# Will this change to a Trainium2 kernel pass its check?

The kernel runs 3 model parts in a row (persimmon, moonl, qwen317) on the 8 cores of one Trainium2 chip. It is written with Tile and Bass and kept as a source tree under src/, which a build step joins into one file. The check builds it, runs it in the instruction-level simulator with the race detector on, and compares the outputs with a reference. The source before the change passes.

## The change

~~~diff
--- a/src/common/attend.py
+++ b/src/common/attend.py
@@ -23,7 +23,7 @@
     def __init__(self, job, view):
         m = job.mem
         self.job, self.view = job, view
-        self.score_banks = Ring([m.banks[0:2], m.banks[2:4]])
+        self.score_pairs, self.score_banks = Ring([m.banks[0:2], m.banks[2:4]]), m.ring(*view.score_banks)
         self.flip_banks, self.mix_bank = m.ring(4, 5), m.banks[6]
         self.out_banks, self.late_banks = m.ring(7), m.ring(7, 0, 1, 2, 3)
         self.third_banks = m.ring(3)
@@ -59,8 +59,9 @@
             yield self.output(self.late_banks)
     def scores(self, u):
         job, pe = self.job, self.job.pe
-        banks = self.score_banks.next()
-        u.pair, u.banks = banks[0].pair, banks if u.keys > 512 else banks[:1]
+        u.banks = self.score_pairs.next() if u.keys > 512 else [self.score_banks.next()]
+        u.pair = u.banks[0].pair
+        u.s = u.pair[:, : u.keys] if u.keys > 512 else u.banks[0].f32[:, : u.keys]
         job.touch(u.pair, job.mem.table16, *self.view.operands[0])
         hold(pe, *(b.free for b in u.banks), *self.view.score_marks(u.tile))
         for start in range(0, u.keys, 512):
@@ -68,14 +69,14 @@
             terms = self.view.score_terms(u.head, u.tile, slice(start, stop))
             for j, (q, k) in enumerate(terms):
                 ends = stop < u.keys and j == len(terms) - 1
-                pe.matmul(u.pair[:, start:stop], q, k, start=j == 0, stop=ends)
-        u.scored = job.P.tick(pe.matmul(u.pair[:, u.keys - 128 : u.keys], job.ident, job.causal, start=False, stop=True))
+                pe.matmul(u.s[:, start:stop], q, k, start=j == 0, stop=ends)
+        u.scored = job.P.tick(pe.matmul(u.s[:, u.keys - 128 : u.keys], job.ident, job.causal, start=False, stop=True))
     def soften(self, u):
         job = self.job
         u.probs, room = self.probs.next(), self.rooms.next()
         top, u.total = room[:, 0:1], room[:, 1:2]
         job.touch(u.pair, self.room, u.probs.t)
-        u.p, s = u.probs.t[:, : u.keys], u.pair[:, : u.keys]
+        u.p, s = u.probs.t[:, : u.keys], u.s
         hold(job.dve, u.scored)
         maxed = job.V.tick(job.dve.tensor_reduce(top, s, AX.X, Op.max, negate=True))
         hold(job.act, maxed, u.probs.free)
--- a/src/moonl/attention.py
+++ b/src/moonl/attention.py
@@ -5,6 +5,7 @@
 class View:
     prefix, heads, chunks, chunks_a_step = "m_", HEADS, 3, 3
     dve_copies = maximum_last = True
+    score_banks = 0, 1, 2
     def __init__(self, job, marks):
         self.job, self.mem, self.marks = job, job.mem, marks
         m = job.mem
--- a/src/persimmon/attention.py
+++ b/src/persimmon/attention.py
@@ -3,6 +3,7 @@
 class View:
     prefix, heads, chunks, chunks_a_step = "p_", HEADS, 4, 1
     dve_copies = False
+    score_banks = 0, 2
     maximum_last = False
     def __init__(self, job):
         self.job, self.mem = job, job.mem
--- a/src/persimmon/middle.py
+++ b/src/persimmon/middle.py
@@ -8,7 +8,7 @@
 def blocks_of(ap, n):
     return ap[:, : BLOCKS * n].rearrange("p (k r) -> p k r", k=BLOCKS)
 def sum_columns(job, group, banks):
-    m, act, dve, tiles = job.mem, job.act, job.dve, GROUPS[group]
+    m, act, tiles = job.mem, job.act, GROUPS[group]
     half, first, width = tiles[0] // 3, RUN * (tiles[0] % 3), RUN * len(tiles) * BLOCKS
     rows, received, res = getattr(m, f"rows{half}"), [getattr(m, f"recv{t}") for t in tiles], getattr(m, f"resP{group}")
     job.touch(rows, res, m.sumsP)
@@ -20,17 +20,19 @@
     hold(act, full)
     for i, bank in enumerate(banks):
         cut = slice(share * i, share * i + share)
-        copied = job.A.tick(act.activation(m.sumsP[:, cut], bank.f32[:, :share], Act.Copy))
-    hold(dve, copied)
-    for i, bank in enumerate(banks):
-        bank.free = job.V.tick(dve.tensor_copy(flat[:, share * i : share * i + share], bank.f32[:, :share]))
-    return copied, bank.free
-def center(job, group, summed, bank):
-    m, act, dve, n, (copied, kept) = job.mem, job.act, job.dve, RUN * len(GROUPS[group]), summed
-    res, sums, centered = getattr(m, f"resP{group}"), blocks_of(m.sumsP, n), blocks_of(m.centeredP, n)
-    job.touch(res, m.sumsP, m.centeredP, m.squaresP, m.scaledP, m.vec_cols, bank.pair)
-    full = totals(job, lambda k: sums[:, k, :], BLOCKS, n, bank, copied)
-    hold(dve, full, kept)
+        act.activation(m.sumsP[:, cut], bank.f32[:, :share], Act.Copy)
+        bank.free = job.A.tick(act.activation(flat[:, cut], bank.f32[:, :share], Act.Copy))
+    return bank.free
+def mean(job, group, copied, bank):
+    m, n = job.mem, RUN * len(GROUPS[group])
+    sums = blocks_of(m.sumsP, n)
+    job.touch(m.sumsP)
+    return copied, totals(job, lambda k: sums[:, k, :], BLOCKS, n, bank, copied), bank
+def center(job, group, totalled):
+    m, act, dve, n, (copied, full, bank) = job.mem, job.act, job.dve, RUN * len(GROUPS[group]), totalled
+    res, centered = getattr(m, f"resP{group}"), blocks_of(m.centeredP, n)
+    job.touch(res, m.centeredP, m.squaresP, m.scaledP, m.vec_cols, bank.pair)
+    hold(dve, full, copied)
     mean = over_blocks(bank.f32[:, :n], BLOCKS)
     bank.free = job.V.tick(dve.scalar_tensor_tensor(centered, mean, -1.0 / WIDTH, res[:], Op.mult, Op.add))
     hold(act, bank.free)
--- a/src/persimmon/program.py
+++ b/src/persimmon/program.py
@@ -57,12 +57,13 @@
         with job.section():
             summed = middle.sum_columns(job, group, [m.banks[5]])
             advance(steps, 1)
-            centered = middle.center(job, group, summed, m.banks[4])
+            totalled = middle.mean(job, group, summed, m.banks[4])
             advance(steps, 1)
-            rooted = middle.root(job, group, centered, m.banks[5])
+            centered = middle.center(job, group, totalled)
             advance(steps, 1)
+            rooted = middle.root(job, group, centered, m.banks[4])
+            rows = tile(t)
             normed = middle.norm(job, group, rooted)
-            rows = tile(t)
         x.scatter(received[t][:], rows[:])
         x.gather(getattr(m, f"gathered{group}")[:], normed[:])
     with job.section():
@@ -74,7 +75,7 @@
         up.blocks(0, range(0, 4))
         summed = middle.sum_columns(job, 2, m.banks[6:8])
         up.blocks(0, range(4, 5))
-        centered = middle.center(job, 2, summed, m.banks[4])
+        centered = middle.center(job, 2, middle.mean(job, 2, summed, m.banks[4]))
         up.blocks(0, range(5, 6))
         normed = middle.norm(job, 2, middle.root(job, 2, centered, m.banks[5]))
     x.gather(m.gathered2[:, :, :8], normed[:, :8])
~~~

## Review

The diff gives score tiles of at most 512 keys a new ring, score_banks, beside score_pairs over the same four banks. This read of src/common/attend.py, the first file in the diff, asks which instructions set and wait on the free mark of a bank, and in which order scores, soften, flips and outputs are issued.

~~~text
$ cat -n src/common/attend.py | sed -n '1,80p'
1	from concourse import mybir
2	from src.common.arena import BF16, F32
3	from src.common.order import Ring, Slot, hold
4	Op, Act = mybir.AluOpType, mybir.ActivationFunctionType
5	AX = mybir.AxisListType
6	def place(mem, prefix, at, phases):
7	    for i in range(2):
8	        mem.place(f"{prefix}probs{i}", (128, 768), BF16, at + 1536 * i, phases)
9	        mem.place(f"{prefix}probsT{i}", (128, 768), BF16, at + 3072 + 1536 * i, phases)
10	        mem.place(f"{prefix}mixT{i}", (128, 256), BF16, at + 6144 + 512 * i, phases)
11	    mem.place(f"{prefix}soft_room", (128, 8), F32, at + 7168, phases)
12	def advance(steps, n):
13	    for _ in range(n):
14	        assert next(steps) is None
15	def finish(steps):
16	    while (done := next(steps)) is None:
17	        pass
18	    return done
19	class Unit:
20	    def __init__(self, tile, head):
21	        self.tile, self.head, self.keys = tile, head, 128 * (tile + 1)
22	class Attention:
23	    def __init__(self, job, view):
24	        m = job.mem
25	        self.job, self.view = job, view
26	        self.score_banks = Ring([m.banks[0:2], m.banks[2:4]])
27	        self.flip_banks, self.mix_bank = m.ring(4, 5), m.banks[6]
28	        self.out_banks, self.late_banks = m.ring(7), m.ring(7, 0, 1, 2, 3)
29	        self.third_banks = m.ring(3)
30	        pair = lambda name: Ring([Slot(getattr(m, f"{view.prefix}{name}{i}")) for i in range(2)])
31	        self.probs, self.flips, self.mixes = pair("probs"), pair("probsT"), pair("mixT")
32	        self.room = getattr(m, f"{view.prefix}soft_room")
33	        self.rooms = Ring([self.room[:, 2 * i : 2 * i + 2] for i in range(4)])
34	        self.chunks, self.copies = [], []
35	    def tiles(self, tiles, send):
36	        units = [Unit(t, h) for t in tiles for h in range(self.view.heads)]
37	        n = len(units)
38	        last = self.view.maximum_last
39	        for i in range(-2, n + 1):
40	            if i + 2 < n:
41	                self.scores(units[i + 2])
42	            if 0 <= i + 1 < n and not last:
43	                self.soften(units[i + 1])
44	            done = [self.output(self.out_banks)] if len(self.chunks) > 1 and self.view.chunks_a_step > 1 else []
45	            if 0 <= i < n:
46	                self.flip(units[i])
47	            if i >= 1:
48	                self.mix(units[i - 1])
49	            if 0 <= i + 1 < n and last:
50	                self.soften(units[i + 1])
51	            if self.chunks:
52	                done.append(self.output(self.out_banks))
53	            if self.chunks and self.view.chunks_a_step > 2:
54	                done.append(self.output(self.third_banks if i > 3 else self.out_banks))
55	            if i >= 1 and units[i - 1].head == self.view.heads - 1:
56	                self.collect(units[i - 1], send())
57	            yield done[-1] if done else None
58	        while self.chunks:
59	            yield self.output(self.late_banks)
60	    def scores(self, u):
61	        job, pe = self.job, self.job.pe
62	        banks = self.score_banks.next()
63	        u.pair, u.banks = banks[0].pair, banks if u.keys > 512 else banks[:1]
64	        job.touch(u.pair, job.mem.table16, *self.view.operands[0])
65	        hold(pe, *(b.free for b in u.banks), *self.view.score_marks(u.tile))
66	        for start in range(0, u.keys, 512):
67	            stop = min(start + 512, u.keys)
68	            terms = self.view.score_terms(u.head, u.tile, slice(start, stop))
69	            for j, (q, k) in enumerate(terms):
70	                ends = stop < u.keys and j == len(terms) - 1
71	                pe.matmul(u.pair[:, start:stop], q, k, start=j == 0, stop=ends)
72	        u.scored = job.P.tick(pe.matmul(u.pair[:, u.keys - 128 : u.keys], job.ident, job.causal, start=False, stop=True))
73	    def soften(self, u):
74	        job = self.job
75	        u.probs, room = self.probs.next(), self.rooms.next()
76	        top, u.total = room[:, 0:1], room[:, 1:2]
77	        job.touch(u.pair, self.room, u.probs.t)
78	        u.p, s = u.probs.t[:, : u.keys], u.pair[:, : u.keys]
79	        hold(job.dve, u.scored)
80	        maxed = job.V.tick(job.dve.tensor_reduce(top, s, AX.X, Op.max, negate=True))
~~~

Lines 62-65 take the next pair, keep both banks above 512 keys and else the first alone, and hold the PE on the free marks of the banks kept and on score_marks; the setter of free was not in the part returned, which ended at line 80. The order of issue is in lines 39-57. For i > 3, and with more than two chunks a step, line 54 sends an output to third_banks, bank 3 by line 29. Continuing from the cut: where are free marks set, and on what ground do flip, mix, output and collect write banks?

~~~text
$ cat -n src/common/attend.py | sed -n '80,159p'
80	        maxed = job.V.tick(job.dve.tensor_reduce(top, s, AX.X, Op.max, negate=True))
81	        hold(job.act, maxed, u.probs.free)
82	        u.exped = job.A.tick(job.act.activation(u.p, s, Act.Exp, bias=top, accum_out=u.total))
83	        for bank in u.banks:
84	            bank.free = u.exped
85	    def flip(self, u):
86	        job, dve, pe = self.job, self.job.dve, self.job.pe
87	        hold(dve, u.exped)
88	        inverted = job.V.tick(dve.reciprocal(u.total, u.total))
89	        hold(dve, inverted)
90	        ready = job.V.tick(dve.tensor_scalar(u.p, u.p, u.total, None, Op.mult))
91	        u.bank = self.flip_banks.next()
92	        job.touch(u.bank.pair, self.room, u.probs.t, job.mem.table16)
93	        hold(pe, ready, u.bank.free)
94	        for k in range(u.tile + 1):
95	            cut = slice(128 * k, 128 * k + 128)
96	            last = pe.transpose(u.bank.b16[:, cut], u.p[:, cut], job.ident)
97	        u.probs.free = u.turned = job.P.tick(last)
98	    def mix(self, u):
99	        job, pe, view = self.job, self.job.pe, self.view
100	        u.flips = self.flips.next()
101	        job.touch(u.flips.t, self.mix_bank.pair, u.bank.pair, *view.operands[1])
102	        hold(job.dve, u.turned, u.flips.free)
103	        u.bank.free = job.V.tick(job.dve.tensor_copy(u.flips.t[:, : u.keys], u.bank.b16[:, : u.keys]))
104	        hold(pe, u.bank.free, *view.value_marks(u.tile))
105	        if u.head == 0:
106	            hold(pe, self.mix_bank.free)
107	        rows, cols = view.mix_place(u.head)
108	        for k in range(u.tile + 1):
109	            flipped = u.flips.t[:, 128 * k : 128 * k + 128]
110	            last = pe.matmul(self.mix_bank.f32[rows, cols], view.values(u.head, k), flipped, start=k == 0, stop=k == u.tile)
111	        u.flips.free = u.mixed = job.P.tick(last)
112	    def collect(self, u, out):
113	        job, slot = self.job, self.mixes.next()
114	        job.touch(slot.t, self.mix_bank.pair)
115	        hold(job.act, u.mixed, slot.free)
116	        self.mix_bank.free = job.A.tick(job.act.activation(slot.t[:], self.mix_bank.f32[:, :256], Act.Copy))
117	        self.chunks = [(u.tile, slot, self.mix_bank.free, out, n) for n in range(self.view.chunks)]
118	    def output(self, banks):
119	        job, pe, view = self.job, self.job.pe, self.view
120	        tile, slot, mixed, out, n = self.chunks.pop(0)
121	        bank, cut = banks.next(), slice(512 * n, 512 * n + 512)
122	        job.touch(bank.pair, slot.t, out, *view.operands[2])
123	        hold(pe, mixed, bank.free, *view.out_marks)
124	        for k in range(2):
125	            last = pe.matmul(bank.f32, slot.t[:, 128 * k : 128 * k + 128], view.out_weights(k, cut), start=k == 0, stop=k == 1)
126	        slot.free = self.read = job.P.tick(last)
127	        if (banks is self.late_banks or view.dve_copies) and n % 2:
128	            hold(job.dve, slot.free)
129	            bank.free = job.V.tick(job.dve.tensor_copy(out[:, cut], bank.f32))
130	        else:
131	            hold(job.act, slot.free)
132	            bank.free = job.A.tick(job.act.activation(out[:, cut], bank.f32, Act.Copy))
133	        self.copies.append(bank.free)
134	        if n == view.chunks - 1:
135	            copies, self.copies = self.copies, []
136	            return tile, out, copies
~~~

Those lines answer both: line 84, in soften, sets the free marks of a unit's score banks, and lines 40-43 and 49-50 put soften after the next unit's scores. Hazard one: a pair and a single bank of consecutive units overlap on a stale free. Hazard two: outputs through bank 3 or late_banks meeting pending scores. From the name tiles at line 35: in which order do programs feed tiles, and with what heads?

~~~text
$ grep -rnE '\.tiles\(|Attention\(|HEADS\b.*=|heads, chunks|late_banks|third_banks|score_banks|def (ring|touch|hold|section|tick|totals|over_blocks|root|norm)\b|^class (Ring|Slot|Bank)|maximum_last|middle\.|sumsP|centeredP|resP|banks\[' src
src/ending.py:9:    banks, flip_bank = m.ring(0, 1, 2, 3), m.banks[4]
src/ending.py:13:        return [prepare.flip_keys(job, pair, m.banks[i]) for pair, i in zip(pairs, numbers)]
src/ending.py:24:        summed = middle.sum_columns(job, 1, m.banks[6])
src/ending.py:26:        rooted = middle.root(job, summed, m.banks[4])
src/ending.py:27:        middle.token_residual(job, m.ring(5, 6, 7))
src/ending.py:28:        own = middle.norm(job, rooted)
src/ending.py:38:        summed = middle.sum_columns(job, 2, m.banks[6])
src/ending.py:43:        rooted = middle.root(job, summed, m.banks[7])
src/ending.py:46:        own = middle.norm(job, rooted)
src/ending.py:60:        enter.columns(job, m.recv5, m.banks[6])
src/ending.py:63:        enter.measure(job, m.banks[7])
src/ending.py:64:        project.project(job, m.banks[5])
src/ending.py:68:        early = [tail.columns_out(job, g, m.banks[6 + g]) for g in range(2)]
src/ending.py:74:        scored = attend.scores(job, m.banks[5])
src/ending.py:75:        softened = attend.soften(job, m.banks[5], scored)
src/ending.py:82:        mixed = attend.values(job, m.banks[5])
src/ending.py:83:        sent = tail.columns_out(job, 2, m.banks[6])
src/ending.py:89:        sent = tail.columns_out(job, 3, m.banks[7])
src/ending.py:93:        rows.turn(0, m.banks[0:2])
src/ending.py:94:        rows.turn(1, m.banks[2:4])
src/ending.py:99:            rows.turn(g, m.banks[2 * g - 4 : 2 * g - 2])
src/handover.py:8:    marks = [tail.columns_out(job, tiles, m.banks[6 + i]) for i, tiles in enumerate((((0, 1), (2,)), ((3, 4),))[half])]
src/handover.py:29:        own, normed = enter.norm(job, 0, squared, m.banks[5])
src/handover.py:37:        ready = enter.latent(job, 0, own, normed, m.banks[6])
src/handover.py:39:        lat = enter.flip_latent(job, 0, ready, m.banks[7])
src/handover.py:48:        own, normed = enter.norm(job, 1, squared, m.banks[5])
src/handover.py:51:        project.turn_tables(job, m.banks[4], [lowered])
src/handover.py:53:        ready = enter.latent(job, 1, own, normed, m.banks[6])
src/handover.py:57:        lat = enter.flip_latent(job, 1, ready, m.banks[7])
src/handover.py:65:    steps = attention.begin(job, projection.marks).tiles(ORDER, job.send_rows)
src/handover.py:69:        last = tail.columns_out(job, (5,), m.banks[4])
src/handover.py:70:        tail.rows_out(job, 0, job.xT_marks[0], [m.banks[5], m.banks[7]])
src/handover.py:71:        job.rows1_marks = tail.rows_out(job, 1, last, [m.banks[6], m.banks[4]])
src/moonl/config.py:2:HEADS, PLAIN, TURNED, VALUE = 2, 128, 64, 128
src/moonl/mlp.py:27:            banks[0].free = job.A.tick(act.activation(slot.t[:, :width], banks[0].f32[:, :width], Act.Silu))
src/moonl/mlp.py:28:            hold(dve, fulls[1], banks[0].free)
src/moonl/mlp.py:32:            up = banks[1].f32[:, :width].rearrange("p (r t i) -> p r t i", **order)
src/moonl/mlp.py:33:            banks[1].free = slot.free = job.V.tick(dve.tensor_tensor(out, gate, up, Op.mult))
src/moonl/enter.py:19:def norm(job, half, squared, bank):
src/moonl/attention.py:6:    prefix, heads, chunks, chunks_a_step = "m_", HEADS, 3, 3
(113 lines in all)
~~~

The 40 lines shown of 113 gave two heads for moonl (src/moonl/config.py line 2) and one feeding of tiles in ORDER at src/handover.py line 65; persimmon's feeding was cut off. The diff edits src/persimmon/program.py around sum_columns. This read asks in which tile order persimmon's attention runs, and which banks sum_columns, mean, center and root share with its steps.

~~~text
$ cat -n src/persimmon/program.py | sed -n '1,80p'
1	from src.common.attend import advance, finish
2	from src.common.warm import keep
3	from src.persimmon import attention, middle, mlp, tail
4	from src.persimmon.opening import Opening
5	def opening(job, vectors):
6	    m, x, waiting = job.mem, job.exchange, []
7	    def step():
8	        done = next(steps)
9	        if done:
10	            job.result([done[1]], done[2])
11	            waiting.append(done[:2])
12	    with x.block([m.first1[:]], sends=1):
13	        with job.section():
14	            first = Opening(job)
15	        x.gather(m.first1[:], m.firstT1[:])
16	    with job.section():
17	        first.projections(vectors)
18	        steps = attention.begin(job).tiles(range(6), job.send_rows)
19	        advance(steps, 2)
20	        for t in (3, 4, 5):
21	            for i in range(4):
22	                first.quarter(t, i)
23	                step()
24	                if i == 0:
25	                    first.flip(t - 2, 7)
26	                    first.measure(t - 1)
27	                if i == 1:
28	                    first.finish(t - 1)
29	            first.begin(t)
30	        step()
31	        keep(job, job.mem.banks[5], 3)
32	        first.flip(4, 7)
33	        first.measure(5)
34	        step()
35	        keep(job, job.mem.banks[4], 3)
36	        step()
37	        keep(job, job.mem.banks[5], 3)
38	        first.finish(5)
39	        step()
40	        keep(job, job.mem.banks[4], 3)
41	        first.flip(5, 7)
42	        first.close()
43	    return first.own, steps, waiting
44	def attention_and_up(job, own, steps, waiting, begun, raised):
45	    m, x, job.own_marks = job.mem, job.exchange, own
46	    received = m.numbered("recv", range(6))
47	    def tile(t):
48	        _, rows, copies = finish(steps)
49	        job.result([rows], copies)
50	        return rows
51	    for t, rows in waiting:
52	        x.scatter(received[t][:], rows[:])
53	    with job.section():
54	        rows = tile(2)
55	    x.scatter(received[2][:], rows[:])
56	    for group, t in ((0, 3), (1, 4)):
57	        with job.section():
58	            summed = middle.sum_columns(job, group, [m.banks[5]])
59	            advance(steps, 1)
60	            centered = middle.center(job, group, summed, m.banks[4])
61	            advance(steps, 1)
62	            rooted = middle.root(job, group, centered, m.banks[5])
63	            advance(steps, 1)
64	            normed = middle.norm(job, group, rooted)
65	            rows = tile(t)
66	        x.scatter(received[t][:], rows[:])
67	        x.gather(getattr(m, f"gathered{group}")[:], normed[:])
68	    with job.section():
69	        rows = tile(5)
70	    x.scatter(received[5][:], rows[:])
71	    assert next(steps, None) is None
72	    up = mlp.Up(job)
73	    with job.section():
74	        up.blocks(0, range(0, 4))
75	        summed = middle.sum_columns(job, 2, m.banks[6:8])
76	        up.blocks(0, range(4, 5))
77	        centered = middle.center(job, 2, summed, m.banks[4])
78	        up.blocks(0, range(5, 6))
79	        normed = middle.norm(job, 2, middle.root(job, 2, centered, m.banks[5]))
80	    x.gather(m.gathered2[:, :, :8], normed[:, :8])
~~~

Line 18 and the diff answer: tiles come as range(6), and advance now falls between mean and center, both on bank 4, which flip_banks shares. Hazard three: a flip overwrites the totals before center reads them. Counting flips needs persimmon's heads, ring's order, and the body of totals, the call in the middle.py hunk. Where are totals, HEADS, ORDER, ring, touch and hold defined?

~~~text
$ grep -rnE 'def (totals|ring|touch|hold|section|tick|begin|over_blocks|keep|next)\b|^[A-Z_, ]*(HEADS|ORDER)\b.*=|class (Ring|Slot|Bank)|import.*totals|b16|flip_banks' src
src/qwen317/prepare.py:11:        last = pe.transpose(bank.b16[:, 128 * i : 128 * i + 128], src, job.ident)
src/qwen317/prepare.py:18:            bank.free = job.A.tick(job.act.activation(dst, bank.b16, mybir.ActivationFunctionType.Copy))
src/qwen317/prepare.py:20:            bank.free = job.V.tick(job.dve.tensor_copy(dst, bank.b16))
src/qwen317/attend.py:15:    flipped = job.P.tick(pe.transpose(flip_bank.b16[:, :ROWS], m.qkr3[:, 0, :], job.ident[:ROWS, :ROWS]))
src/qwen317/attend.py:17:    flip_bank.free = job.spread3_ready = job.V.tick(spread(job, m.spread_q[:], flip_bank.b16[:, :ROWS]))
src/qwen317/attend.py:58:        piece = flip_bank.b16[:, ROWS * j : ROWS * j + ROWS]
src/qwen317/attend.py:61:    flip_bank.free = job.pT3_ready = V.tick(dve.tensor_copy(m.pT3[:], flip_bank.b16[:, : ROWS * PAST_BLOCKS]))
src/moonl/config.py:2:HEADS, PLAIN, TURNED, VALUE = 2, 128, 64, 128
src/moonl/config.py:6:ORDER = (0, 1, 4, 3, 2)
src/moonl/tail.py:35:                    last = pe.transpose(bank.b16[:, 128 * k : 128 * k + 128], slot.t[:, half * i + k, :], job.ident)
src/moonl/tail.py:37:                cut, src_rows = slice(768 * i, 768 * i + 768), bank.b16[:, :768]
src/moonl/project.py:21:            last = pe.transpose(bank.b16[:, 128 * t : 128 * t + 128], m.wide_angles[:, j, t, :], job.ident)
src/moonl/project.py:23:        src = bank.b16[:, : 128 * TILES].rearrange("p (t i) -> p t i", t=TILES)
src/moonl/enter.py:58:        piece = flip_bank.b16[:, n * k : n * k + n]
src/moonl/enter.py:63:        act.activation(out[:, k, :], flip_bank.b16[:, n * k : n * k + n], Act.Copy, scale=column(job, "moonl_g_c", k))
src/moonl/enter.py:64:    flip_bank.free = job.A.tick(act.activation(out[:, 3, :], flip_bank.b16[:, 3 * n : 4 * n], Act.Copy))
src/moonl/attention.py:35:def begin(job, marks):
src/common/flip.py:16:            last = pe.transpose(bank.b16[:, rows * at : rows * at + rows], block(k), job.ident[:rows, :rows])
src/common/flip.py:19:        src = runs(bank.b16[:, : rows * len(ks)].rearrange("p (k r) -> p k r", r=rows))[:, :, keep]
src/common/warm.py:2:def keep(job, bank, n):
src/common/arena.py:7:class Bank:
src/common/arena.py:11:        self.b16 = self.f32.bitcast(BF16)
src/common/arena.py:34:    def ring(self, *numbers):
src/common/tables.py:55:    flipped = job.P.tick(job.pe.transpose(bank.b16[:, :n], m.vec_rows[:n, :], job.ident[:n, :n]))
src/common/tables.py:57:    bank.free = job.cols_ready = job.V.tick(job.dve.tensor_copy(m.vec_cols[:, :n], bank.b16[:, :n]))
src/common/order.py:8:    def tick(self, inst):
src/common/order.py:19:def hold(engine, *marks):
src/common/order.py:28:class Ring:
src/common/order.py:31:    def next(self):
src/common/order.py:34:class Slot:
src/common/columns.py:29:def totals(job, parts, blocks, n, bank, ready):
src/common/columns.py:42:def over_blocks(rows, blocks):
src/common/job.py:25:    def section(self):
src/common/job.py:36:    def touch(self, *tensors):
src/common/attend.py:27:        self.flip_banks, self.mix_bank = m.ring(4, 5), m.banks[6]
src/common/attend.py:91:        u.bank = self.flip_banks.next()
src/common/attend.py:96:            last = pe.transpose(u.bank.b16[:, cut], u.p[:, cut], job.ident)
src/common/attend.py:103:        u.bank.free = job.V.tick(job.dve.tensor_copy(u.flips.t[:, : u.keys], u.bank.b16[:, : u.keys]))
src/persimmon/config.py:2:HEADS, HEAD, TURN = 4, 64, 16
src/persimmon/tail.py:35:            last = pe.transpose(bank.b16[:48, 128 * k : 128 * k + 128], columns[:, share * i + k, :], job.ident)
(48 lines in all)
~~~

The grep located each: src/common/columns.py line 29, src/common/order.py lines 8-34, src/common/job.py lines 25-36, moonl ORDER (0, 1, 4, 3, 2) and persimmon HEADS 4; begin was shown for moonl; persimmon's is called through its attention module at program.py line 18. The order decides hazard one, so marks come first. What do tick, hold and Ring.next in src/common/order.py do: any wait beyond the marks passed to hold?

~~~text
$ cat -n src/common/order.py | sed -n '1,50p'
1	from typing import NamedTuple
2	class Mark(NamedTuple):
3	    sem: object
4	    n: int
5	class Clock:
6	    def __init__(self, tc, name):
7	        self.sem, self.n = tc.alloc_semaphore(name), 0
8	    def tick(self, inst):
9	        inst.then_inc(self.sem, 1)
10	        self.n += 1
11	        return Mark(self.sem, self.n)
12	    def last(self):
13	        return Mark(self.sem, self.n)
14	class Known:
15	    counts = {}
16	    @classmethod
17	    def nothing(cls):
18	        cls.counts = {}
19	def hold(engine, *marks):
20	    latest = {}
21	    for m in marks:
22	        if m is not None and m.n > Known.counts.get((id(engine), id(m.sem)), 0):
23	            if id(m.sem) not in latest or m.n > latest[id(m.sem)].n:
24	                latest[id(m.sem)] = m
25	    for key, m in latest.items():
26	        Known.counts[id(engine), key] = m.n
27	        engine.wait_ge(m.sem, m.n)
28	class Ring:
29	    def __init__(self, items):
30	        self.items, self.k = list(items), 0
31	    def next(self):
32	        self.k += 1
33	        return self.items[(self.k - 1) % len(self.items)]
34	class Slot:
35	    def __init__(self, t):
36	        self.t, self.free = t, None
~~~

The grep placed totals at src/common/columns.py line 29, the function that the new mean calls, on bank 4 for groups 0 and 1. Hazard three rests on it: does totals set bank.free, or does it leave the mark of an earlier reader so that a flip issued between mean and center finds nothing to wait for?

~~~text
$ cat -n src/common/columns.py | sed -n '1,50p'
1	from src.common.norms import inverse_root
2	from src.common.order import hold
3	from src.common.tables import adder
4	RUN = 16
5	def sums(job, tiles, blocks, bank):
6	    pe, pick, n = job.pe, adder(job, 0, RUN), len(tiles) * blocks
7	    job.touch(job.mem.table16, bank.pair)
8	    hold(pe, bank.free)
9	    for at in range(n):
10	        tile, k = tiles[at // blocks], at % blocks
11	        out = bank.f32[:, RUN * at : RUN * at + RUN]
12	        last = pe.matmul(out, tile[:, 128 * k : 128 * k + 128], pick, start=at == 0, stop=at == n - 1)
13	    return job.P.tick(last)
14	def block_sums(job, tiles, blocks, banks, base=None):
15	    pe, pick, n, share = job.pe, adder(job, 0, RUN), RUN * len(tiles), blocks // len(banks)
16	    job.touch(job.mem.table16, *(b.pair for b in banks))
17	    hold(pe, *(b.free for b in banks))
18	    place = lambda k: (banks[k // share].f32, n * (k % share))
19	    for k in range(blocks if base else 0):
20	        out, at = place(k)
21	        pe.matmul(out[:, at : at + n], base[0][:, 128 * k : 128 * k + 128], base[1], start=k % share == 0, stop=False)
22	    for k in range(blocks):
23	        out, at = place(k)
24	        for j, tile in enumerate(tiles):
25	            first, ends = not base and k % share == j == 0, k % share == share - 1 and j == len(tiles) - 1
26	            cut = slice(at + RUN * j, at + RUN * j + RUN)
27	            last = pe.matmul(out[:, cut], tile[:, 128 * k : 128 * k + 128], pick, start=first, stop=ends)
28	    return job.P.tick(last)
29	def totals(job, parts, blocks, n, bank, ready):
30	    pe = job.pe
31	    job.touch(job.mem.ones, bank.pair)
32	    hold(pe, ready, job.ones_ready, bank.free)
33	    for k in range(blocks):
34	        last = pe.matmul(bank.f32[:, :n], job.mem.ones[:], parts(k), start=k == 0, stop=k == blocks - 1)
35	    return job.P.tick(last)
36	def roots(job, squares, blocks, out, bank, scale, eps, squared):
37	    n = out.shape[-1]
38	    bank.free = inverse_root(job, out, bank.f32[:, :n], scale, eps, totals(job, squares, blocks, n, bank, squared))
39	    return bank.free
40	def over_rows(columns, n):
41	    return columns.unsqueeze(2).broadcast_to([128, columns.shape[-1], n])
42	def over_blocks(rows, blocks):
43	    return rows.unsqueeze(1).broadcast_to([128, blocks, rows.shape[-1]])
~~~

hold waits on the passed marks alone, minus those already known (order.py lines 19-27); Ring.next cycles from item 0. totals waits on bank.free at columns.py line 32 and never sets it in lines 29-35, so the mark stays old until center. One guard remains: job.touch. Do section and touch in src/common/job.py add ordering between engines, within or across sections?

~~~text
$ cat -n src/common/job.py | sed -n '1,60p'
1	from contextlib import contextmanager
2	from src.common.arena import Arena
3	from src.common.exchange import Exchange
4	from src.common.order import Clock, Known, hold
5	from src.common.stream import Stream
6	class Job:
7	    def __init__(self, tc, ins, outs):
8	        Known.nothing()
9	        self.tc, self.nc, self.ins, self.outs = tc, tc.nc, ins, outs
10	        nc = tc.nc
11	        self.pe, self.dve, self.act, self.pool, self.sp = nc.tensor, nc.vector, nc.scalar, nc.gpsimd, nc.sync
12	        self.P, self.V, self.A, self.G = (Clock(tc, f"{n}_count") for n in ("pe", "dve", "act", "pool"))
13	        self.mem = Arena(nc)
14	        self.early, self.late = tc.alloc_semaphore("section_open"), tc.alloc_semaphore("section_result")
15	        self.stream = Stream(self, depth=12)
16	        self.exchange = Exchange(self)
17	        self.rank_on_act, self._rank = self.act.partition_id(), None
18	        self.done, self.results, self.sends = None, [], 0
19	    @property
20	    def rank(self):
21	        if self._rank is None:
22	            self._rank = self.sp.partition_id()
23	        return self._rank
24	    @contextmanager
25	    def section(self):
26	        self.done, self.results = {(self.early, 1): [], (self.late, 1): []}, []
27	        with self.tc.tile_critical(done=self.done):
28	            self.pe.nop().then_inc(self.early, 1)
29	            yield
30	            hold(self.pool, *self.results)
31	            self.pool.nop().then_inc(self.late, 1)
32	        self.done = None
33	    def send_rows(self):
34	        self.sends = self.sends % 3 + 1
35	        return getattr(self.mem, f"send{self.sends - 1}")
36	    def touch(self, *tensors):
37	        listed = self.done[self.early, 1]
38	        for t in tensors:
39	            if all(t.name != x.name for x in listed):
40	                listed.append(t[:])
41	    def result(self, tensors, marks):
42	        self.done[self.late, 1] += [t[:] for t in tensors]
43	        self.results += marks
~~~

Lines 25-43 show touch only appends tensors to the done list of the section's tile_critical. Next, from the View hunks: which arguments build moonl's Attention, does a subclass or override alter the flip or score rings, and which marks do score_marks, value_marks and out_marks give?

~~~text
$ grep -rnE '^|x{0}' src/moonl/attention.py
1:from concourse import mybir
2:from src.common.attend import Attention
3:from src.common.order import hold
4:from src.moonl.config import HEADS, VALUE
5:class View:
6:    prefix, heads, chunks, chunks_a_step = "m_", HEADS, 3, 3
7:    dve_copies = maximum_last = True
8:    def __init__(self, job, marks):
9:        self.job, self.mem, self.marks = job, job.mem, marks
10:        m = job.mem
11:        self.operands = [m.qnT, m.knT, m.qrz, m.krT], [m.v2], [m.wo2]
12:        self.out_marks = (job.wo2_ready,)
13:    def score_marks(self, tile):
14:        upto = slice(0, tile + 1)
15:        return [self.marks["qn"][tile], self.marks["qr"][tile], self.job.qr_cleared, *self.marks["kn"][upto], *self.marks["kr"][upto]]
16:    def score_terms(self, head, tile, keys):
17:        m = self.mem
18:        flat = lambda t: t.rearrange("p t i -> p (t i)")
19:        plain = (m.qnT[:, head, tile, :], flat(m.knT[:, head])[:, keys])
20:        return [plain, (m.qrz[:, head, tile, :], flat(m.krT[:])[:, keys])]
21:    def value_marks(self, tile):
22:        return self.marks["v"][: tile + 1]
23:    def values(self, head, block):
24:        return self.mem.v2[:, block, VALUE * head : VALUE * head + VALUE]
25:    def mix_place(self, head):
26:        return slice(0, 128), slice(128 * head, 128 * head + 128)
27:    def out_weights(self, block, cut):
28:        return self.mem.wo2[:, block, cut]
29:def silence_copy(job):
30:    m = job.mem
31:    job.touch(m.wo2, m.core_flags)
32:    hold(job.pool, job.wo2_mark, job.flag_mark)
33:    rows = m.wo2[:, 0, :]
34:    job.wo2_ready = job.G.tick(job.pool.tensor_scalar(rows, rows, m.core_flags[:, 0:1], None, mybir.AluOpType.mult))
35:def begin(job, marks):
36:    return Attention(job, View(job, marks))
~~~

moonl builds the plain Attention (lines 35-36), and its score marks come from self.marks and qr_cleared, none from soften. With ORDER (0, 1, 4, 3, 2) and two heads, a tile of 256 keys precedes one of 640. Found by the first bank grep at src/handover.py line 65: what runs between the steps, and could it order that pair after the pending softmax?

~~~text
$ cat -n src/handover.py | sed -n '40,95p'
40	        job.touch(out)
41	    x.gather(m.latent0[:], lat[:])
42	    with job.section():
43	        squared = enter_half(job, 1)
44	        rest, lowered = mlp.down(job, 5, out, banks, (), range(3, 4))
45	        job.result([out], [*copies, *rest])
46	    x.scatter(m.recv5[:], out[:])
47	    with job.section():
48	        own, normed = enter.norm(job, 1, squared, m.banks[5])
49	    x.gather(m.tokens1[:], own[:])
50	    with job.section():
51	        project.turn_tables(job, m.banks[4], [lowered])
52	        projection.arrange(0)
53	        ready = enter.latent(job, 1, own, normed, m.banks[6])
54	        qwen317_plan.load_keys(job, range(2), [job.P.last()])
55	        asked = projection.queries(0)
56	        job.result([m.tokens0], [asked])
57	        lat = enter.flip_latent(job, 1, ready, m.banks[7])
58	    x.gather(m.latent1[:], lat[:])
59	    return projection
60	def down_and_entry(job):
61	    m, x, banks, pages = job.mem, job.exchange, job.mem.ring(0, 1, 2, 3), tail.pages(job)
62	    job.xT_marks, job.normed_mark, job.latn_read = [None, None], None, None
63	    job.kcache_marks = [None] * 4
64	    projection = second_half(job, banks, *first_half(job, banks))
65	    steps = attention.begin(job, projection.marks).tiles(ORDER, job.send_rows)
66	    with job.section():
67	        projection.keys_values(0)
68	        advance(steps, 2)
69	        last = tail.columns_out(job, (5,), m.banks[4])
70	        tail.rows_out(job, 0, job.xT_marks[0], [m.banks[5], m.banks[7]])
71	        job.rows1_marks = tail.rows_out(job, 1, last, [m.banks[6], m.banks[4]])
72	    for i in (0, 2, 4):
73	        x.to_first(pages[i : i + 2], i)
74	    with job.section():
75	        advance(steps, 2)
76	        projection.banks, projection.swap_banks = m.ring(0, 1, 7), m.ring(4)
77	        projection.arrange(1)
78	        asked = projection.queries(1)
79	        job.result([m.tokens1], [asked])
80	        projection.keys_values(1)
81	        qwen317_plan.load_small(job, [asked])
82	    with job.tc.If(job.rank < 1):
83	        x.store_own(job.outs[0], pages, range(6))
84	        x.store_others(job.outs[0], pages, range(6))
85	    return steps
~~~

Lines 68 and 75-80 answer: two advances of 2 leave unit 3 scored but unsoftened, then projection uses banks 0, 1, 7; nothing shown there waits for that softmax. Rings now decide, with m.ring at src/common/arena.py line 34: does it keep the given order of the same Bank objects, and do b16, f32 and pair share bytes?

~~~text
$ cat -n src/common/arena.py | sed -n '1,50p'
1	from concourse import mybir
2	from src.common.order import Ring
3	F32, BF16 = mybir.dt.float32, mybir.dt.bfloat16
4	SIZE = {F32: 4, BF16: 2}
5	BASE = 16512
6	BYTES = 212736
7	class Bank:
8	    def __init__(self, pair, half):
9	        self.pair = pair
10	        self.f32 = pair[:, 512 * half : 512 * half + 512]
11	        self.b16 = self.f32.bitcast(BF16)
12	        self.free = None
13	class Arena:
14	    def __init__(self, nc):
15	        self.nc, self.placed, self.mem = nc, [], {}
16	        self.slab = nc.alloc_sbuf_tensor("slab", [128, BYTES], mybir.dt.uint8)
17	        self.pairs = [nc.alloc_psum_tensor(f"pair{i}", [128, 1024], F32) for i in range(4)]
18	        self.banks = [Bank(self.pairs[i // 2], i % 2) for i in range(8)]
19	    def place(self, name, shape, dtype, at, phases):
20	        size = SIZE[dtype]
21	        for n in shape[1:]:
22	            size *= n
23	        assert at % 32 == 0 and at + size <= BYTES, (name, at, size)
24	        for other, lo, hi, first, last in self.placed:
25	            apart = at >= hi or lo >= at + size or phases[0] > last or first > phases[1]
26	            assert apart, f"{name} at {at}+{size} meets {other} at {lo}..{hi}"
27	        self.placed.append((name, at, at + size, *phases))
28	        self.mem[name] = self.nc.alloc_sbuf_tensor_at(name, list(shape), dtype, offset=BASE + at)
29	        return self.mem[name]
30	    def __getattr__(self, name):
31	        return self.__dict__["mem"][name]
32	    def numbered(self, name, numbers):
33	        return [self.mem[f"{name}{i}"] for i in numbers]
34	    def ring(self, *numbers):
35	        return Ring(self.banks[i] for i in numbers)
~~~

ring keeps order over shared Bank objects, and f32 and b16 view the same half of a pair (lines 7-18, 34-35). For hazard three the index of each flip depends on persimmon's begin, called at program.py line 18, and its View in the diff. Does src/persimmon/attention.py use the plain Attention with one chunk a step, and what are its marks?

~~~text
$ cat -n src/persimmon/attention.py | sed -n '1,50p'
1	from src.common.attend import Attention
2	from src.persimmon.config import HEAD, HEADS
3	class View:
4	    prefix, heads, chunks, chunks_a_step = "p_", HEADS, 4, 1
5	    dve_copies = False
6	    maximum_last = False
7	    def __init__(self, job):
8	        self.job, self.mem = job, job.mem
9	        self.operands = [job.mem.qz, job.mem.kT], [job.mem.v], [job.mem.wo]
10	        self.out_marks = job.wo_marks
11	    def score_marks(self, tile):
12	        return [self.job.q_cleared, *self.job.qkT_marks[: tile + 1]]
13	    def score_terms(self, head, tile, keys):
14	        return [(self.mem.qz[:, head, 128 * tile : 128 * tile + 128], self.mem.kT[:, head // 2, keys])]
15	    def value_marks(self, tile):
16	        return self.job.v_marks[: tile + 1]
17	    def values(self, head, block):
18	        return self.mem.v[:, block, HEAD * head : HEAD * head + HEAD]
19	    def mix_place(self, head):
20	        start = HEAD * (head % 2)
21	        return slice(start, start + HEAD), slice(128 * (head // 2), 128 * (head // 2) + 128)
22	    def out_weights(self, block, cut):
23	        return self.mem.wo[:, block, cut]
24	def begin(job):
25	    return Attention(job, View(job))
~~~

The last lines answer: persimmon runs the plain Attention, one output chunk a step, and its View's marks are q_cleared, qkT_marks, v_marks and wo_marks; where they are set was not read. Hazards one and three fire on printed lines. Two stays partly open: late_banks and third_banks were not worked through, nor middle.root and middle.norm. Which result does the check print for the changed kernel?

## Verdict

1. The change gives short score tiles their own ring (moonl banks 0, 1, 2; persimmon 0, 2) and splits center into mean and center, with a step between them for groups 0 and 1.
2. Persimmon scores: tiles 0 to 3 with 4 heads take 16 turns of a two-bank ring, ending on bank 2; tile 4 then starts at pair 0:2. Consecutive units stay apart.
3. Moonl scores: ORDER 0, 1, 4 with 2 heads gives units 0 to 3 banks 0, 1, 2, 0. Unit 4 (640 keys) takes banks 0 and 1. attend.py lines 40-50 issue scores of unit 4 before soften of unit 3, and lines 83-84, in soften, set the free marks of a unit's score banks, so hold sees no mark of unit 3's softmax. The old pair ring put unit 3 on bank 2. Also, handover.py lines 75-80 put projection on banks 0, 1, 7 while unit 3 is unsoftened.
4. Persimmon totals: 2 + 12 + 4 steps reach i = 15, tile(2) reaches 16, the first advance 17, the second 18. Flip 18 is even and takes bank 4. totals (columns.py lines 29-35) leaves bank.free old, so the transposes can overwrite the totals before center reads them on DVE. The old center wrote and read within one call.
5. job.touch and hold add no wait for these (job.py 36-40, order.py 19-27). Bank 3 and late outputs, and root and norm, remain open but weigh less. Step 4 and, in step 3, the overlap of units 3 and 4 are unordered accesses: data race.

Forecast: data race.

## The check

~~~text
tile_stack_persimmon_moonl_qwen317.py: 44 modules, 2393 lines
E   concourse.bass_interp.WorkerRaceCondition: Worker process crashed during simulation: 1 (exit code 1), 2 (exit code 1), 3 (exit code 1), 4 (exit code 1), 5 (exit code 1), 6 (exit code 1), 7 (exit code 1), 8 (exit code 1)
E   Worker 1 raised bass_rust.PsumBankConflict: PSUM bank conflict (core 0): DVE READ(pair2) and the earlier PE WRITE(pair2) both use PSUM bank 4, partitions 0-31, and nothing orders them: the earlier instruction is PE instruction #547 and engine DVE is only synchronized with PE instructions through #539. Two engines may not access one 2048-byte PSUM bank within the same 32-partition quadrant at the same time, reads included and whether or not their bytes overlap (here partitions 0-127 on PE and 0-127 on DVE): the bank is one single-ported RAM per partition and the hardware does not arbitrate. On trn2 the NEFF runs to completion and NRT reports TRAINIUM_NC_ERROR_TYPE_PSUM_COLLISION (NRT_EXEC_COMPLETED_WITH_ERR, code 1004), a colliding read can return corrupted data and a colliding Activation or DVE write is mostly dropped; measured for every pairing of a PE write, an Activation read or write and a DVE read or write in one block, clean across quadrants and across banks. Order the two with a semaphore wait, or put them on different banks. (neuron-cc's scheduler fences such pairs, in a 
E   Prior Instruction I-1601 :  PE Matmult out=[dt.bfloat16@pair2_set+512:[[2048, 128], [1, 128]]] in=[dt.bfloat16@timed_kernel/table16_178_set:[[608, 128], [1, 128]], dt.bfloat16@timed_kernel/p_probs0_156_set+512:[[768, 128], [1, 128]]] start_tensor_calc=True stop_tensor_calc=True is_transpose=True tile_size=(128, 128) tile_position=(0, 0)  update:S[pe_count]++1 layer=timed_kernel
E   Current Instruction I-1616 : DVE TensorScalarPtr wait:S[pe_count]>=106 out=[dt.float32@timed_kernel/centeredP_151_set:[[768, 128], [1, 512]]] in=[dt.float32@pair2_set:[[1024, 128], [0, 16], [1, 32]], -0.00048828125, dt.float32@timed_kernel/resP0_144_set:[[512, 128], [1, 512]]] op0=AluOpType.mult reverse0=False op1=AluOpType.add reverse1=False apply_transpose=False is_tensor_scalar_addr=False is_scalar_tensor_tensor=True is_tensor_tensor_scan=False negate_second_output=False  update:S[dve_count]++1 layer=timed_kernel
E   Prior WRITE AP: PhysicalAccessPattern(ap=[[2048, 128], [1, 128]], offset=512, dtype=dt.bfloat16, dynamic_ap_info=None, memref='pair2', memsetref='pair2_set', shape_register=None, bass_ap=None)
E   Current READ AP: PhysicalAccessPattern(ap=[[1024, 128], [0, 16], [1, 32]], offset=0, dtype=dt.float32, dynamic_ap_info=None, memref='pair2', memsetref='pair2_set', shape_register=None, bass_ap=None)
E   Prior Instruction Traceback:
E     File "test_sim_stack_persimmon_moonl_qwen317.py", line 1161, in test_tile_stack_persimmon_moonl_qwen317
E       _rtest()
E     File "test_sim_stack_persimmon_moonl_qwen317.py", line 867, in test_tile_stack_persimmon_moonl_qwen317
E       _ret = tile_stack_persimmon_moonl_qwen317_kernel(tc, ins, outs)
E     File "src/main.py:9, in tile_stack_persimmon_moonl_qwen317_kernel
E       schedule__run(common_job__Job(tc, ins, outs))
E     File "src/schedule.py:25, in schedule__run
E       persimmon_program__attention_and_up(job, *opened, begun, raised)
E     File "src/persimmon/program.py:61, in persimmon_program__attention_and_up
E       common_attend__advance(steps, 1)
E     File "src/common/attend.py:14, in common_attend__advance
E       assert next(steps) is None
E     File "src/common/attend.py:46, in tiles
E       self.flip(units[i])
E     File "src/common/attend.py:97, in flip
E       last = pe.transpose(u.bank.b16[:, cut], u.p[:, cut], job.ident)
E   Current Instruction Traceback:
E     File "test_sim_stack_persimmon_moonl_qwen317.py", line 1161, in test_tile_stack_persimmon_moonl_qwen317
E       _rtest()
E     File "test_sim_stack_persimmon_moonl_qwen317.py", line 867, in test_tile_stack_persimmon_moonl_qwen317
E       _ret = tile_stack_persimmon_moonl_qwen317_kernel(tc, ins, outs)
E     File "src/main.py:9, in tile_stack_persimmon_moonl_qwen317_kernel
E       schedule__run(common_job__Job(tc, ins, outs))
E     File "src/schedule.py:25, in schedule__run
E       persimmon_program__attention_and_up(job, *opened, begun, raised)
E     File "src/persimmon/program.py:62, in persimmon_program__attention_and_up
E       centered = persimmon_middle__center(job, group, totalled)
E     File "src/persimmon/middle.py:37, in persimmon_middle__center
E       bank.free = job.V.tick(dve.scalar_tensor_tensor(centered, mean, -1.0 / persimmon_config__WIDTH, res[:], persimmon_middle__Op.mult, persimmon_middle__Op.add))
E   (The other workers' errors are in this exception's `raised`, and on stderr.)
1 failed
~~~

## Finding the cause

The check printed a PSUM bank conflict: flip's PE transpose of bank 4 at program.py line 61 against center's DVE read at line 62, as hazard three said. The moonl overlap is not in the message. For a patch the moonl ring's neighbours matter: which code after src/handover.py line 85 advances the returned steps, and where does projection take its banks?

~~~text
$ grep -rnE 'down_and_entry|advance\(|finish\(|next\(steps|projection\.banks|swap_banks|self\.banks = |banks\.next\(\)' src
src/handover.py:60:def down_and_entry(job):
src/handover.py:68:        advance(steps, 2)
src/handover.py:75:        advance(steps, 2)
src/handover.py:76:        projection.banks, projection.swap_banks = m.ring(0, 1, 7), m.ring(4)
src/qwen317/finish.py:26:    m, pe, pick, used = job.mem, job.pe, adder(job, 0, SEQUENCES), [banks.next() for _ in CHUNKS]
src/moonl/mlp.py:9:        self.job, self.banks = job, m.ring(0, 1, 2, 3)
src/moonl/mlp.py:18:            slot, fulls, banks = self.silus.next(), [], [self.banks.next() for _ in range(2)]
src/moonl/project.py:34:        self.job, self.banks, self.swap_banks = job, m.ring(0, 1, 2, 3), m.ring(4, 5)
src/moonl/project.py:39:        bank = self.banks.next()
src/moonl/project.py:68:        swapped = self.swap_banks.next()
src/moonl/project.py:113:            bank = self.banks.next()
src/moonl/program.py:9:        _, rows, copies = finish(steps)
src/moonl/program.py:17:        advance(steps, 1)
src/moonl/program.py:27:    assert next(steps, None) is None
src/schedule.py:26:            steps = handover.down_and_entry(job)
src/common/products.py:8:        bank, cut = banks.next(), slice(512 * n, 512 * n + 512)
src/common/arena.py:18:        self.banks = [Bank(self.pairs[i // 2], i % 2) for i in range(8)]
src/common/fold.py:9:        bank, cut = banks.next(), slice(512 * n, 512 * n + 512)
src/common/attend.py:12:def advance(steps, n):
src/common/attend.py:14:        assert next(steps) is None
src/common/attend.py:15:def finish(steps):
src/common/attend.py:16:    while (done := next(steps)) is None:
src/common/attend.py:62:        u.banks = self.score_pairs.next() if u.keys > 512 else [self.score_banks.next()]
src/common/attend.py:92:        u.bank = self.flip_banks.next()
src/common/attend.py:122:        bank, cut = banks.next(), slice(512 * n, 512 * n + 512)
src/persimmon/opening.py:68:    def finish(self, t):
src/persimmon/opening.py:69:        self.rotation.finish(self.sets[t])
src/persimmon/opening.py:88:        self.finish(0)
src/persimmon/opening.py:95:        self.finish(1)
src/persimmon/mlp.py:9:        self.job, self.banks = job, m.ring(0, 1, 2, 3)
src/persimmon/mlp.py:32:        job, bank = self.job, self.banks.next()
src/persimmon/program.py:8:        done = next(steps)
src/persimmon/program.py:19:        advance(steps, 2)
src/persimmon/program.py:28:                    first.finish(t - 1)
src/persimmon/program.py:38:        first.finish(5)
src/persimmon/program.py:48:        _, rows, copies = finish(steps)
src/persimmon/program.py:59:            advance(steps, 1)
src/persimmon/program.py:61:            advance(steps, 1)
src/persimmon/program.py:63:            advance(steps, 1)
src/persimmon/program.py:72:    assert next(steps, None) is None
(41 lines in all)
~~~

After line 85 the steps go on in src/moonl/program.py lines 9, 17 and 27; projection uses ring 0, 1, 2, 3 first (project.py line 34), then 0, 1, 7 (handover.py line 76). Which banks does other work take between the steps there, while a score may be pending?

~~~text
$ cat -n src/moonl/program.py | sed -n '1,60p'
1	from src.common.attend import advance, finish
2	from src.moonl import middle
3	from src.moonl.config import ORDER, WIDTH
4	def attention_and_middle(job, steps):
5	    m, x = job.mem, job.exchange
6	    def scatter(t, rows):
7	        x.scatter(getattr(m, f"recv{t}")[:, :WIDTH], rows[:, :WIDTH])
8	    def traced():
9	        _, rows, copies = finish(steps)
10	        job.result([rows], copies)
11	        return rows
12	    for t in ORDER[:3]:
13	        with job.section():
14	            rows = traced()
15	        scatter(t, rows)
16	    with job.section():
17	        advance(steps, 1)
18	        summed = middle.sum_columns(job, 0, m.banks[0])
19	        rows = traced()
20	    scatter(ORDER[3], rows)
21	    with job.section():
22	        own = middle.norm(job, middle.root(job, summed, m.banks[4]))
23	    x.gather(m.group0[:], own[:])
24	    with job.section():
25	        rows = traced()
26	    scatter(ORDER[4], rows)
27	    assert next(steps, None) is None
~~~

The same grep showed the banks of projection at src/moonl/project.py lines 34, 39, 68 and 113. This read asks which methods take a bank there, for the banks met by projection after src/handover.py line 76.

~~~text
$ cat -n src/moonl/project.py | sed -n '30,109p'
30	        hold(job.pool, job.qr_cleared)
31	class Projection:
32	    def __init__(self, job):
33	        m = job.mem
34	        self.job, self.banks, self.swap_banks = job, m.ring(0, 1, 2, 3), m.ring(4, 5)
35	        self.marks = {n: [None] * TILES for n in ("qn", "qr", "kn", "kr", "v")}
36	        self.turned = self.moved = None
37	    def columns(self, half, weights, blocks, source):
38	        job, pe, width = self.job, self.job.pe, 128 * len(HALVES[half])
39	        bank = self.banks.next()
40	        job.touch(bank.pair)
41	        hold(pe, bank.free)
42	        for k in range(blocks):
43	            last = pe.matmul(bank.f32[:, :width], weights(k), source(k), start=k == 0, stop=k == blocks - 1)
44	        return bank, job.P.tick(last)
45	    def note(self, name, half, mark):
46	        for t in HALVES[half]:
47	            self.marks[name][t] = mark
48	    def queries(self, half):
49	        job, m, pe, dve, act, V = self.job, self.job.mem, self.job.pe, self.job.dve, self.job.act, self.job.V
50	        tokens, tiles = getattr(m, f"tokens{half}"), HALVES[half]
51	        width, part = 128 * len(tiles), slice(tiles[0], tiles[-1] + 1)
52	        source = lambda k: tokens[:, :, k, :]
53	        by_core = lambda ap: ap.rearrange("p (r t i) -> p r t i", r=8, t=len(tiles))
54	        by_tile = lambda ap: ap.rearrange("p t (r i) -> p r t i", r=8)
55	        job.touch(m.wq2, m.qnT, m.qrz, m.table16, m.turn2_0, m.turn2_1, m.qraw, m.qt, m.qx)
56	        hold(pe, *job.wq2_marks)
57	        raw = m.qraw[:, :width]
58	        bank, full = self.columns(half, lambda k: m.wq2[:, k, 256:], BLOCKS, source)
59	        hold(act, full, self.turned)
60	        dst = by_tile(raw.rearrange("p (t c) -> p t c", t=len(tiles)))
61	        bank.free = copied = job.A.tick(act.activation(dst, by_core(bank.f32[:, :width]), Act.Copy))
62	        for h in range(HEADS):
63	            bank, full = self.columns(half, lambda k: m.wq2[:, k, PLAIN * h : PLAIN * h + PLAIN], BLOCKS, source)
64	            hold(act, full)
65	            dst = by_tile(m.qnT[:, h, part, :])
66	            bank.free = job.A.tick(act.activation(dst, by_core(bank.f32[:, :width]), Act.Copy, scale=SCALE))
67	            self.note("qn", half, bank.free)
68	        swapped = self.swap_banks.next()
69	        job.touch(swapped.pair)
70	        hold(pe, copied, swapped.free)
71	        done = job.P.tick(pe.matmul(swapped.f32[:, :width], swap(job), raw, start=True, stop=True))
72	        flat = lambda t: t[:, part, :].rearrange("p t c -> p (t c)")
73	        hold(dve, copied, job.turn2_ready)
74	        dve.tensor_tensor(m.qt[:, :width], raw, flat(m.turn2_0), Op.mult)
75	        hold(dve, done)
76	        swapped.free = V.tick(dve.tensor_tensor(m.qx[:, :width], swapped.f32[:, :width], flat(m.turn2_1), Op.mult))
77	        hold(dve, swapped.free)
78	        for h in range(HEADS):
79	            rows = slice(TURNED * h, TURNED * h + TURNED)
80	            dst = m.qrz[rows, h, part, :].rearrange("p t c -> p (t c)")
81	            self.turned = V.tick(dve.tensor_tensor(dst, m.qt[rows, :width], m.qx[rows, :width], Op.add))
82	        self.note("qr", half, self.turned)
83	        return full
84	    def arrange(self, half):
85	        job, m, tiles, marks = self.job, self.job.mem, HALVES[half], []
86	        latent, part = getattr(m, f"latent{half}"), slice(tiles[0], tiles[-1] + 1)
87	        job.touch(m.krT, m.latp)
88	        by_tile = lambda ap: ap.rearrange("p t (r i) -> p r t i", r=8)
89	        for k in range(LATENT_BLOCKS + 1):
90	            dst = m.latp[:, k, part, :] if k < LATENT_BLOCKS else m.krT[:, part, :]
91	            src = latent[:, :, k, :].rearrange("p r (t i) -> p r t i", i=16)
92	            if k % 2:
93	                marks.append(job.A.tick(job.act.activation(by_tile(dst), src, Act.Copy)))
94	            else:
95	                marks.append(job.V.tick(job.dve.tensor_copy(by_tile(dst), src)))
96	        self.moved = marks[:LATENT_BLOCKS]
97	        self.note("kr", half, marks[-1])
98	        job.result([latent], marks[-2:])
99	    def keys_values(self, half):
100	        job, m, pe, dve, act, tiles = self.job, self.job.mem, self.job.pe, self.job.dve, self.job.act, HALVES[half]
101	        part, width = slice(tiles[0], tiles[-1] + 1), 128 * len(tiles)
102	        job.touch(m.wlift, m.knT, m.v2, m.latp)
103	        hold(pe, job.wlift_mark, *self.moved)
104	        source = lambda k: m.latp[:, k, part, :].rearrange("p t c -> p (t c)")
105	        for h in range(HEADS):
106	            bank, full = self.columns(half, lambda k: m.wlift[:, k, 256 * h : 256 * h + PLAIN], LATENT_BLOCKS, source)
107	            hold(act, full)
108	            dst = m.knT[:, h, part, :].rearrange("p t c -> p (t c)")
109	            bank.free = job.A.tick(act.activation(dst, bank.f32[:, :width], Act.Copy))
~~~

src/moonl/program.py lines 12-19 show other bank work, sum_columns on bank 0, after the third tile and one more step; project.py takes banks in columns at line 39, held on free at line 41, and also at lines 68 and 113. Before moving mean, what do center, root and norm in src/persimmon/middle.py hold, write and free on their bank?

~~~text
$ cat -n src/persimmon/middle.py | sed -n '8,75p'
8	def blocks_of(ap, n):
9	    return ap[:, : BLOCKS * n].rearrange("p (k r) -> p k r", k=BLOCKS)
10	def sum_columns(job, group, banks):
11	    m, act, tiles = job.mem, job.act, GROUPS[group]
12	    half, first, width = tiles[0] // 3, RUN * (tiles[0] % 3), RUN * len(tiles) * BLOCKS
13	    rows, received, res = getattr(m, f"rows{half}"), [getattr(m, f"recv{t}") for t in tiles], getattr(m, f"resP{group}")
14	    job.touch(rows, res, m.sumsP)
15	    hold(job.pe, *job.own_marks[half])
16	    selection = own_selection(job, 48)[:, first : first + RUN * len(tiles)]
17	    full = block_sums(job, received, BLOCKS, banks, (rows, selection))
18	    job.result(received, [full])
19	    flat, share = res[:].rearrange("p k r -> p (k r)"), width // len(banks)
20	    hold(act, full)
21	    for i, bank in enumerate(banks):
22	        cut = slice(share * i, share * i + share)
23	        act.activation(m.sumsP[:, cut], bank.f32[:, :share], Act.Copy)
24	        bank.free = job.A.tick(act.activation(flat[:, cut], bank.f32[:, :share], Act.Copy))
25	    return bank.free
26	def mean(job, group, copied, bank):
27	    m, n = job.mem, RUN * len(GROUPS[group])
28	    sums = blocks_of(m.sumsP, n)
29	    job.touch(m.sumsP)
30	    return copied, totals(job, lambda k: sums[:, k, :], BLOCKS, n, bank, copied), bank
31	def center(job, group, totalled):
32	    m, act, dve, n, (copied, full, bank) = job.mem, job.act, job.dve, RUN * len(GROUPS[group]), totalled
33	    res, centered = getattr(m, f"resP{group}"), blocks_of(m.centeredP, n)
34	    job.touch(res, m.centeredP, m.squaresP, m.scaledP, m.vec_cols, bank.pair)
35	    hold(dve, full, copied)
36	    mean = over_blocks(bank.f32[:, :n], BLOCKS)
37	    bank.free = job.V.tick(dve.scalar_tensor_tensor(centered, mean, -1.0 / WIDTH, res[:], Op.mult, Op.add))
38	    hold(act, bank.free)
39	    squared = job.A.tick(act.activation(m.squaresP[:, : BLOCKS * n], m.centeredP[:, : BLOCKS * n], Act.Square))
40	    hold(dve, bank.free)
41	    gain = over_rows(all_columns(job, "persimmon_g_m", BLOCKS), n)
42	    return squared, job.V.tick(dve.tensor_tensor(blocks_of(m.scaledP, n), centered, gain, Op.mult))
43	def root(job, group, centered, bank):
44	    m, n, (squared, scaled) = job.mem, RUN * len(GROUPS[group]), centered
45	    squares = blocks_of(m.squaresP, n)
46	    job.touch(m.squaresP, m.rootsP)
47	    return scaled, roots(job, lambda k: squares[:, k, :], BLOCKS, m.rootsP[:, :n], bank, 1.0 / WIDTH, EPS, squared)
48	def norm(job, group, rooted):
49	    m, dve, V, n, out = job.mem, job.dve, job.V, RUN * len(GROUPS[group]), getattr(job.mem, f"flipped{group}")
50	    scaled = blocks_of(m.scaledP, n)
51	    job.touch(m.scaledP, m.rootsP, m.vec_cols)
52	    hold(dve, *rooted)
53	    last = V.tick(dve.tensor_tensor(scaled, scaled, over_blocks(m.rootsP[:, :n], BLOCKS), Op.mult))
54	    hold(dve, last)
55	    bias = over_rows(all_columns(job, "persimmon_b_m", BLOCKS), n)
56	    normed = V.tick(dve.tensor_tensor(out[:], scaled, bias, Op.add))
57	    job.result([out], [normed])
58	    return out
~~~

The lines answer: totals leaves the mark of bank 4 alone, and center, line 37, sets it; root frees its bank within its own call. Moonl units 3 and 4 still share bank 0, a separate cause left for its own patch. Does the check stop naming bank 4 once mean and center stand on one side of a step?

The message names PSUM bank 4: the PE transpose of flip (attend.py line 97, from program.py line 61) writes it, and center's DVE read (middle.py line 37, program.py line 62) follows with no order. The change put mean before that advance and center after it. totals in mean leaves bank.free old, since center sets it. The steps so far are 2 + 12 + 4 to i = 15, tile(2) to 16, then 17 and 18; flip 18 is even, so flip_banks gives bank 4, and its hold finds nothing newer. Cure: mean and center both follow the second advance and use bank 5: mix 17 has freed it at i = 18, and center frees it before flip 19. root keeps bank 4, freed by mix 18 at i = 19.

~~~diff
--- a/src/persimmon/program.py
+++ b/src/persimmon/program.py
@@ -57,8 +57,8 @@
         with job.section():
             summed = middle.sum_columns(job, group, [m.banks[5]])
             advance(steps, 1)
-            totalled = middle.mean(job, group, summed, m.banks[4])
             advance(steps, 1)
+            totalled = middle.mean(job, group, summed, m.banks[5])
             centered = middle.center(job, group, totalled)
             advance(steps, 1)
             rooted = middle.root(job, group, centered, m.banks[4])
~~~

The bank 4 conflict in persimmon likely goes. The check likely still fails with a race in moonl: bank 0 is given to unit 3, then to projection after handover.py line 76 and to unit 4, before the softmax of unit 3 has read it.

~~~text
tile_stack_persimmon_moonl_qwen317.py: 44 modules, 2393 lines
E   concourse.bass_interp.WorkerRaceCondition: Worker process crashed during simulation: 4 (exit code 1), 5 (exit code 1), 6 (exit code 1), 7 (exit code 1), 8 (exit code 1)
E   Worker 4 raised bass_rust.PsumBankConflict: PSUM bank conflict (core 3): DVE READ(pair0) and the earlier PE WRITE(pair0) both use PSUM bank 0, partitions 0-31, and nothing orders them: the earlier instruction is PE instruction #1718 and engine DVE is only synchronized with PE instructions through #1716. Two engines may not access one 2048-byte PSUM bank within the same 32-partition quadrant at the same time, reads included and whether or not their bytes overlap (here partitions 0-127 on PE and 0-127 on DVE): the bank is one single-ported RAM per partition and the hardware does not arbitrate. On trn2 the NEFF runs to completion and NRT reports TRAINIUM_NC_ERROR_TYPE_PSUM_COLLISION (NRT_EXEC_COMPLETED_WITH_ERR, code 1004), a colliding read can return corrupted data and a colliding Activation or DVE write is mostly dropped; measured for every pairing of a PE write, an Activation read or write and a DVE read or write in one block, clean across quadrants and across banks. Order the two with a semaphore wait, or put them on different banks. (neuron-cc's scheduler fences such pairs, in 
E   Prior Instruction I-4362 :  PE Matmult out=[dt.float32@pair0_set:[[1024, 128], [1, 512]]] in=[dt.bfloat16@timed_kernel/krT_192_set:[[640, 128], [1, 512]], dt.bfloat16@timed_kernel/qrz_230_set+512:[[1280, 128], [1, 128]]] start_tensor_calc=False stop_tensor_calc=True tile_size=(128, 128) tile_position=(0, 0)  layer=timed_kernel
E   Current Instruction I-4375 : DVE TensorReduce out=[dt.float32@timed_kernel/m_soft_room_216_set+6:[[8, 128], [1, 1]]] in=[dt.float32@pair0_set:[[1024, 128], [1, 256]]] op=AluOpType.max axis=AxisListType.X negate=True  update:S[dve_count]++1 layer=timed_kernel
E   Prior WRITE AP: PhysicalAccessPattern(ap=[[1024, 128], [1, 512]], offset=0, dtype=dt.float32, dynamic_ap_info=None, memref='pair0', memsetref='pair0_set', shape_register=None, bass_ap=None)
E   Current READ AP: PhysicalAccessPattern(ap=[[1024, 128], [1, 256]], offset=0, dtype=dt.float32, dynamic_ap_info=None, memref='pair0', memsetref='pair0_set', shape_register=None, bass_ap=None)
E   Prior Instruction Traceback:
E     File "test_sim_stack_persimmon_moonl_qwen317.py", line 1161, in test_tile_stack_persimmon_moonl_qwen317
E       _rtest()
E     File "test_sim_stack_persimmon_moonl_qwen317.py", line 867, in test_tile_stack_persimmon_moonl_qwen317
E       _ret = tile_stack_persimmon_moonl_qwen317_kernel(tc, ins, outs)
E     File "src/main.py:9, in tile_stack_persimmon_moonl_qwen317_kernel
E       schedule__run(common_job__Job(tc, ins, outs))
E     File "src/schedule.py:27, in schedule__run
E       moonl_program__attention_and_middle(job, steps)
E     File "src/moonl/program.py:14, in moonl_program__attention_and_middle
E       rows = traced()
E     File "src/moonl/program.py:9, in traced
E       _, rows, copies = common_attend__finish(steps)
E     File "src/common/attend.py:16, in common_attend__finish
E       while (done := next(steps)) is None:
E     File "src/common/attend.py:41, in tiles
E       self.scores(units[i + 2])
E     File "src/common/attend.py:72, in scores
E       pe.matmul(u.s[:, start:stop], q, k, start=j == 0, stop=ends)
E   Current Instruction Traceback:
E     File "test_sim_stack_persimmon_moonl_qwen317.py", line 1161, in test_tile_stack_persimmon_moonl_qwen317
E       _rtest()
E     File "test_sim_stack_persimmon_moonl_qwen317.py", line 867, in test_tile_stack_persimmon_moonl_qwen317
E       _ret = tile_stack_persimmon_moonl_qwen317_kernel(tc, ins, outs)
E     File "src/main.py:9, in tile_stack_persimmon_moonl_qwen317_kernel
E       schedule__run(common_job__Job(tc, ins, outs))
E     File "src/schedule.py:27, in schedule__run
E       moonl_program__attention_and_middle(job, steps)
E     File "src/moonl/program.py:14, in moonl_program__attention_and_middle
E       rows = traced()
E     File "src/moonl/program.py:9, in traced
E       _, rows, copies = common_attend__finish(steps)
E     File "src/common/attend.py:16, in common_attend__finish
E       while (done := next(steps)) is None:
...
E       self.soften(units[i + 1])
E     File "src/common/attend.py:81, in soften
E       maxed = job.V.tick(job.dve.tensor_reduce(top, s, common_attend__AX.X, common_attend__Op.max, negate=True))
E   (The other workers' errors are in this exception's `raised`, and on stderr.)
1 failed
~~~

The check no longer names bank 4; it now prints the overlap forecast as hazard one, on bank 0 of pair0, between scores of a tile wider than 512 keys and the softmax of a narrow one. The patch reorders moonl's three-bank ring, worked through on printed lines. Does the check pass with no score bank shared while its softmax is pending?

The message names bank 0 (pair0): the PE matmul of scores writes 512 columns, then soften's DVE reduce reads 256, unordered. The change gave moonl score_banks = 0, 1, 2, so units 0 to 3 take 0, 1, 2, 0 and unit 4, of 640 keys, takes pair 0:2. Its scores precede the softmax of unit 3 in the step (attend.py lines 41 and 50), and bank 0's free is older. Projection on 0, 1, 7 would overlap too. The order 2, 0, 1 gives units 0 to 3 banks 2, 0, 1, 2: unit 3 then meets neither pair 0:2 nor projection, and unit 2 in bank 1 is softened at i = 1. Unit 5 takes pair 2:4 after unit 3's softmax at i = 2; units 6 to 9 take 0, 1, 2, 0.

~~~diff
--- a/src/moonl/attention.py
+++ b/src/moonl/attention.py
@@ -5,7 +5,7 @@
 class View:
     prefix, heads, chunks, chunks_a_step = "m_", HEADS, 3, 3
     dve_copies = maximum_last = True
-    score_banks = 0, 1, 2
+    score_banks = 2, 0, 1
     def __init__(self, job, marks):
         self.job, self.mem, self.marks = job, job.mem, marks
         m = job.mem
~~~

The check likely passes: the three-bank ring stays, unit 3 waits for its softmax in bank 2 while unit 4 takes banks 0 and 1, and the persimmon totals no longer cross a flip.

~~~text
tile_stack_persimmon_moonl_qwen317.py: 44 modules, 2393 lines
Relative error of output 0 in the simulator: 3.547e-03
Relative error of output 1 in the simulator: 4.986e-03
Relative error of output 2 in the simulator: 5.137e-03
1 passed
~~~

The fix was run again with one part left out at a time (lines of the changed kernel):
- src/moonl/attention.py:8: needed; without it: E   concourse.bass_interp.WorkerRaceCondition: Worker process crashed during simulation: 1 (exit code 1), 2 (exit code 1), 3 (exit code 1), 4 (exit code 1)
- src/persimmon/program.py:60: not needed, the check passes without it.
- src/persimmon/program.py:62: needed; without it: E   concourse.bass_interp.WorkerRaceCondition: Worker process crashed during simulation: 1 (exit code 1), 2 (exit code 1), 3 (exit code 1), 4 (exit code 1), 5 (exit code 1), 6 (exit code 1), 7 (exit c

What is left of the fix, which passes:

~~~diff
--- a/src/moonl/attention.py
+++ b/src/moonl/attention.py
@@ -5,7 +5,7 @@
 class View:
     prefix, heads, chunks, chunks_a_step = "m_", HEADS, 3, 3
     dve_copies = maximum_last = True
-    score_banks = 0, 1, 2
+    score_banks = 2, 0, 1
     def __init__(self, job, marks):
         self.job, self.mem, self.marks = job, job.mem, marks
         m = job.mem
--- a/src/persimmon/program.py
+++ b/src/persimmon/program.py
@@ -59,6 +59,7 @@
             advance(steps, 1)
             totalled = middle.mean(job, group, summed, m.banks[4])
             advance(steps, 1)
+            totalled = middle.mean(job, group, summed, m.banks[5])
             centered = middle.center(job, group, totalled)
             advance(steps, 1)
             rooted = middle.root(job, group, centered, m.banks[4])
~~~

## Why

Two PSUM banks were rewritten while a read of the earlier result was still to come. In src/persimmon/program.py, mean put totals into bank 4 and center read them one step later; totals waits on bank.free but does not set it, so the flip in between found no newer mark and transposed into bank 4. The first run names that flip and center. In src/moonl/attention.py, the ring 0, 1, 2 gave unit 3 bank 0, and unit 4's scores wrote pair0 before soften of unit 3; the second run names this. Leaving out either needed line brought back a WorkerRaceCondition. The runs do not isolate the overlap with projection on bank 0. In these runs, the check failed where another write to the bank was issued between a result and its pending read, and held where, at these two places, none was.

Read before the verdict: src/common/attend.py:1-80, src/common/attend.py:80-159, src/persimmon/program.py:1-80, src/common/order.py:1-50, src/common/columns.py:1-50, src/common/job.py:1-60, src/handover.py:40-95, src/common/arena.py:1-50, src/persimmon/attention.py:1-50.
